# Will this change to a Trainium2 kernel pass its check?

The kernel runs 3 model parts in a row (stable3, qwenmoe, mobilellm) on the 8 cores of one Trainium2 chip. It is written with Tile and Bass and kept as a source tree under src/, which a build step joins into one file. The check builds it, runs it in the instruction-level simulator with the race detector on, and compares the outputs with a reference. The source before the change passes.

## The change

~~~diff
--- a/src/mobilellm/attend.py
+++ b/src/mobilellm/attend.py
@@ -88,6 +88,7 @@
     a = dve.inc(nc.vector.tensor_copy(out=pt[:], in_=ps[:96, 0:256].rearrange("p (s r) -> p s r", s=2)[:, :, 0:108]))
     pe.wait(nc.scalar, spread)
     b = act.inc(nc.scalar.copy(out=mem["pn"][:], in_=mem.bank[PN][:SEQ, 0:108]))
+    nc.scalar.preload_act_table(ACT.Silu)
     return a, b
 def mix(kit, shown):
     nc, mem, stream = kit.nc, kit.mem, kit.stream
--- a/src/mobilellm/out.py
+++ b/src/mobilellm/out.py
@@ -2,7 +2,7 @@
 from src.common.lines import section
 from src.mobilellm.config import ROWS_MINE, SEQ, TILES
 OUT, SUM = 3, 4
-def run(kit):
+def run(kit, upto):
     nc, mem, stream = kit.nc, kit.mem, kit.stream
     pe, dve, freed = (kit.lines[n] for n in ("pe", "dve", "freed"))
     x2, pay, sq = mem["x2"], mem["pay"], mem["sq4"]
@@ -13,6 +13,8 @@
             for k in range(TILES):
                 mm = nc.tensor.matmul(mem.bank[OUT][:rows, 64 * i:64 * i + 48], lhsT=w[:, k, first:first + rows], rhs=mix[:, k],
                                       start=k == 0, stop=k == TILES - 1)
+                if i == k == 0:
+                    stream.issue(upto, hold=(pe, pe.inc(mm)))
         stream.free(mm, "mo_o")
         freed.wait(nc.vector, stream.count_of("mo_o"))
         for i, (first, rows) in enumerate(ROWS_MINE):
--- a/src/qwenmoe/layer.py
+++ b/src/qwenmoe/layer.py
@@ -25,23 +25,18 @@
                 sec.ends(line, count, mem.bank[b])
         for t in (mem["gain2"], mem["tab16"], mem.bank[7]):
             sec.ends(lines["act"], lines["act"].total, t)
-def rest_begin(kit):
+def rest(kit, experts):
     mem, freed = kit.mem, kit.lines["freed"]
-    with section(kit, "qw_rest_begin") as sec:
-        down.seed(kit, DOWN_B, B)
-        down.matmuls(kit, "b", DOWN_B, B, experts=(0, 1))
-        for name in ("hid2", "place", "y0"):
-            sec.ends(freed, freed.total, mem[name])
-        for b in DOWN_B:
-            sec.ends(freed, freed.total, mem.bank[b])
-def rest_end(kit):
-    mem = kit.mem
-    with section(kit, "qw_rest_end") as sec:
-        done = down.matmuls(kit, "b", DOWN_B, B, experts=(2, 3))
-        counts = down.store(kit, "b", DOWN_B, B, done, mem["part2"], 1152)
+    with section(kit, f"qw_rest{experts[0]}") as sec:
+        if 0 in experts:
+            down.seed(kit, DOWN_B, B)
+        done = down.matmuls(kit, "b", DOWN_B, B, experts=experts)
+        tensors = [mem["hid2"], *(mem.bank[b] for b in DOWN_B)] + [mem["place"], mem["y0"]] * (0 in experts)
+        counts = {freed: freed.total}
+        if 3 in experts:
+            counts = down.store(kit, "b", DOWN_B, B, done, mem["part2"], 1152)
+            tensors.append(mem["part2"])
         for line, count in counts.items():
-            for name in ("hid2", "part2"):
-                sec.ends(line, count, mem[name])
-            for b in DOWN_B:
-                sec.ends(line, count, mem.bank[b])
+            for t in tensors:
+                sec.ends(line, count, t)
 
--- a/src/schedule.py
+++ b/src/schedule.py
@@ -17,8 +17,8 @@
 def loads(ins):
     b = qwenmoe_config.loads_down(ins, "b", qwenmoe_config.B)
     return (stable3_config.loads(ins) + qwenmoe_config.loads_in(ins) + qwenmoe_config.loads_down(ins, "a", qwenmoe_config.A)
-            + stable3_rest.loads(ins) + mobilellm_config.loads_project(ins) + mobilellm_config.loads_past(ins, "k") + b[:2]
-            + mobilellm_config.loads_past(ins, "v") + b[2:] + mobilellm_config.loads_out(ins) + mobilellm_config.loads_mlp(ins))
+            + stable3_rest.loads(ins) + mobilellm_config.loads_project(ins) + mobilellm_config.loads_past(ins, "k") + b[:1]
+            + mobilellm_config.loads_past(ins, "v") + b[1:3] + mobilellm_config.loads_out(ins) + b[3:] + mobilellm_config.loads_mlp(ins))
 def run(tc, ins, outs):
     kit = Kit(tc, ins, outs)
     mem = kit.mem = Arena(kit.nc)
@@ -36,23 +36,24 @@
     vectors.spread(kit)
     head.run(kit)
     x.at("h2").slots_to_all(mem["ht2"], mem["h2t"])
-    qwenmoe.run(kit, "qw_down_b1")
+    qwenmoe.run(kit, "qw_down_b0")
     x.at("y1 parts").features_to_owners(mem["gotf"], mem["part2"], MINE, hold=True)
     stable3_rest.run(kit)
     x.at("row parts").rows_to_owners((mem["got2"], mem["part2"], 0, 1152), (mem["got_o"], mem["part_o"], 0, 512))
 def third_layer(kit, mem, x):
     nc, outs = kit.nc, kit.outs
-    project.run(kit, "mo_down")
+    project.run(kit, "mo_up")
     x.at("qkv parts").sequences_to_owners(mem["gq"], mem["pq"])
     keys.run(kit)
-    qwenmoe.rest_begin(kit)
+    qwenmoe.rest(kit, (0,))
     attend.run(kit)
     x.at("mix").slots_to_all(mem["mt_all"], mem["mt"])
-    qwenmoe.rest_end(kit)
-    outputs.rows(kit, "y1a", "got2", 0, 3, 384, 5)
-    outputs.rows(kit, "y0r", "got_o", 0, 1, 512, 6)
-    out.run(kit)
+    qwenmoe.rest(kit, (1, 2))
+    outputs.rows(kit, "y1a", "got2", 0, 3, 384, 1)
+    outputs.rows(kit, "y0r", "got_o", 0, 1, 512, 7)
+    out.run(kit, "mo_down")
     x.at("h4").mine_to_all(mem["h4a"], mem["h4b"], mem["pay"], mem["ss_row"], mem["ss_all"])
+    qwenmoe.rest(kit, (3,))
     mlp.run(kit)
     x.at("rest parts").rows_to_owners((mem["got2"], mem["part2"], 1152, 2048))
     x.at("rows").to_rank0(row_pieces(mem["out0"], mem["y0"], 4, 512) + row_pieces(mem["out0"], mem["y0r"], 1, 512, 2048)
~~~

## Review

This look opens src/schedule.py: in what order do the layers, exchanges and loads stand, and which stream names bound each run?

~~~text
$ cat -n src/schedule.py | sed -n '1,80p'
1	from concourse.engine_type import EngineType
2	from src.common import consts, outputs, vectors
3	from src.common.arena import Arena
4	from src.common.exchange import Exchange, mine_pieces, row_pieces
5	from src.common.kit import Kit
6	from src.common.lines import Line
7	from src.common.stream import Stream
8	from src.mobilellm import attend, finish, keys, mlp, out, project
9	from src.mobilellm import config as mobilellm_config
10	from src.mobilellm.config import MINE
11	from src.qwenmoe import config as qwenmoe_config
12	from src.qwenmoe import head
13	from src.qwenmoe import layer as qwenmoe
14	from src.stable3 import config as stable3_config
15	from src.stable3 import layer as stable3
16	from src.stable3 import rest as stable3_rest
17	def loads(ins):
18	    b = qwenmoe_config.loads_down(ins, "b", qwenmoe_config.B)
19	    return (stable3_config.loads(ins) + qwenmoe_config.loads_in(ins) + qwenmoe_config.loads_down(ins, "a", qwenmoe_config.A)
20	            + stable3_rest.loads(ins) + mobilellm_config.loads_project(ins) + mobilellm_config.loads_past(ins, "k") + b[:2]
21	            + mobilellm_config.loads_past(ins, "v") + b[2:] + mobilellm_config.loads_out(ins) + mobilellm_config.loads_mlp(ins))
22	def run(tc, ins, outs):
23	    kit = Kit(tc, ins, outs)
24	    mem = kit.mem = Arena(kit.nc)
25	    kit.lines = {name: Line(tc, name) for name in ("xin", "tab", "vin", "small", "place", "pe", "act", "dve", "pool")}
26	    with mem.stack, tc.manual_schedule(engines={EngineType.Pool, EngineType.SP}), Exchange(kit) as x:
27	        kit.stream = Stream(kit, loads(ins))
28	        consts.embed(kit)
29	        first_layer(kit, mem, x)
30	        second_layer(kit, mem, x)
31	        third_layer(kit, mem, x)
32	def first_layer(kit, mem, x):
33	    stable3.run(kit, "qw_up31")
34	    x.at("y0 parts").rows_to_owners((mem["got1"], mem["part1"], 0, 2048))
35	def second_layer(kit, mem, x):
36	    vectors.spread(kit)
37	    head.run(kit)
38	    x.at("h2").slots_to_all(mem["ht2"], mem["h2t"])
39	    qwenmoe.run(kit, "qw_down_b1")
40	    x.at("y1 parts").features_to_owners(mem["gotf"], mem["part2"], MINE, hold=True)
41	    stable3_rest.run(kit)
42	    x.at("row parts").rows_to_owners((mem["got2"], mem["part2"], 0, 1152), (mem["got_o"], mem["part_o"], 0, 512))
43	def third_layer(kit, mem, x):
44	    nc, outs = kit.nc, kit.outs
45	    project.run(kit, "mo_down")
46	    x.at("qkv parts").sequences_to_owners(mem["gq"], mem["pq"])
47	    keys.run(kit)
48	    qwenmoe.rest_begin(kit)
49	    attend.run(kit)
50	    x.at("mix").slots_to_all(mem["mt_all"], mem["mt"])
51	    qwenmoe.rest_end(kit)
52	    outputs.rows(kit, "y1a", "got2", 0, 3, 384, 5)
53	    outputs.rows(kit, "y0r", "got_o", 0, 1, 512, 6)
54	    out.run(kit)
55	    x.at("h4").mine_to_all(mem["h4a"], mem["h4b"], mem["pay"], mem["ss_row"], mem["ss_all"])
56	    mlp.run(kit)
57	    x.at("rest parts").rows_to_owners((mem["got2"], mem["part2"], 1152, 2048))
58	    x.at("rows").to_rank0(row_pieces(mem["out0"], mem["y0"], 4, 512) + row_pieces(mem["out0"], mem["y0r"], 1, 512, 2048)
59	                          + row_pieces(mem["out1"], mem["y1a"], 3, 384))
60	    x.at("mlp parts").features_to_owners(mem["got4"], mem["part4"], MINE)
61	    nc.sync.dma_start(out=outs[0][:, :], in_=mem["out0"][:])
62	    nc.sync.dma_start(out=outs[1][:, 0:1152], in_=mem["out1"][:])
63	    outputs.rows(kit, "y1b", "got2", 1152, 2, 448, 6)
64	    x.at("rest rows").to_rank0(row_pieces(mem["out1b"], mem["y1b"], 2, 448))
65	    finish.run(kit)
66	    x.at("y2 rows").to_rank0(mine_pieces(mem["out2"], mem["y2"], MINE))
67	    nc.sync.dma_start(out=outs[1][:, 1152:], in_=mem["out1b"][:])
68	    nc.sync.dma_start(out=outs[2][:, :], in_=mem["out2"][:])
~~~

The order is shown: mo_down is issued inside project before the change, qw_down_b1 bounds qwenmoe.run, and mix stands before rest_end. Next is src/common/stream.py: what do issue, hold, free and count_of do with slots and counts?

~~~text
$ cat -n src/common/stream.py | sed -n '1,80p'
1	from dataclasses import dataclass, field
2	from src.common.arena import RING, size_of
3	from src.common.kit import BF16
4	from src.common.lines import Line
5	SEMS = 16
6	@dataclass
7	class Load:
8	    name: str
9	    shape: list
10	    pieces: object
11	    tensor: object = None
12	    ready: int = 0
13	    line: object = None
14	    after: int = -1
15	    dmas: list = field(default_factory=list)
16	class Stream:
17	    def __init__(self, kit, loads):
18	        self.kit, self.loads, self.issued, self.released = kit, loads, 0, 0
19	        self.by_name = {ld.name: ld for ld in loads}
20	        self.lines = [Line(kit.tc, f"load{i}") for i in range(SEMS)]
21	        for line in self.lines:
22	            kit.lines[line.name] = line
23	        self.freed = kit.lines["freed"] = Line(kit.tc, "freed")
24	        self.plan()
25	    def plan(self):
26	        at, spans, counts = 0, [], [0] * SEMS
27	        for i, ld in enumerate(self.loads):
28	            n = size_of(ld.shape, BF16)
29	            if at + n > RING:
30	                at = 0
31	            ld.tensor = self.kit.mem.put(f"w{i}", ld.shape, BF16, self.kit.mem.ring_at + at)
32	            ld.after = max([i - SEMS] + [k for k, (a, b) in enumerate(spans) if a < at + n and at < b])
33	            spans.append((at, at + n))
34	            at += n
35	            ld.line, ld.dmas = self.lines[i % SEMS], ld.pieces(ld.tensor)
36	            counts[i % SEMS] += 16 * len(ld.dmas)
37	            ld.ready = counts[i % SEMS]
38	        for i in range(1, len(self.loads)):
39	            self.loads[i].after = max(self.loads[i].after, self.loads[i - 1].after)
40	    def issue(self, upto, hold=None):
41	        sync = self.kit.nc.sync
42	        if hold:
43	            hold[0].wait(sync, hold[1])
44	        last = self.loads.index(self.by_name[upto])
45	        while self.issued <= last:
46	            ld = self.loads[self.issued]
47	            if ld.after >= 0:
48	                self.freed.wait(sync, ld.after + 1)
49	            for dst, src in ld.dmas:
50	                count = ld.line.inc(sync.dma_start(out=dst, in_=src), 16)
51	            assert count == ld.ready
52	            self.issued += 1
53	    def wait(self, engine, name):
54	        ld = self.by_name[name]
55	        ld.line.wait(engine, ld.ready)
56	        return ld.tensor
57	    def free(self, inst, name):
58	        assert self.loads[self.released].name == name, (name, self.loads[self.released].name)
59	        self.released += 1
60	        self.freed.inc(inst)
61	    def count_of(self, name):
62	        return self.loads.index(self.by_name[name]) + 1
63	    def begin(self):
64	        self.first = self.released, self.issued
65	    def ends(self, sec):
66	        for i in range(self.first[0], self.released):
67	            sec.ends(self.freed, i + 1, self.loads[i].tensor)
68	        for ld in self.loads[max(self.released, self.first[1]):self.issued]:
69	            sec.ends(ld.line, ld.ready, ld.tensor)
~~~

The stream keeps one freed line, frees strictly in load order, and lets a load wait on freed count after+1. The diff of src/schedule.py shows the changed load order and the later rest of expert 3. This look opens src/common/arena.py: at which offsets do the streamed slots, hid2, part2, y1a, y0r, place and the banks lie?

~~~text
$ cat -n src/common/arena.py | sed -n '1,80p'
1	from contextlib import ExitStack
2	from src.common.consts import WIDTH
3	from src.common.kit import BF16, F32
4	FIXED = {
5	    "tab32": ([128, WIDTH], F32), "tab16": ([128, WIDTH], BF16), "place": ([128, 4, 96], BF16), "minus_half": ([128, 12], F32),
6	    "stat": ([128, 64], F32), "x_all": ([96, 2560], BF16), "vec_in": ([10, 512], BF16), "rows": ([4, 864], BF16), "gates_in": ([96, 3], BF16), "vec1f": ([128, 2, 20], F32),
7	    "hid1": ([128, 7, 96], BF16), "y0": ([128, 512], BF16), "gain2": ([128, 512], BF16), "gates": ([128, 3, 96], F32),
8	    "hid2": ([128, 12, 96], BF16), "part2": ([96, 2048], BF16), "part_o": ([96, 512], BF16),
9	    "got2": ([96, 2048], BF16), "got_o": ([96, 512], BF16), "y1a": ([96, 384], BF16), "y1b": ([64, 448], BF16), "y0r": ([32, 512], BF16),
10	    "xt": ([128, 2, 48], BF16), "xg": ([128, 2, 48], BF16), "sq3": ([128, 2, 48], F32), "ga": ([128, 2], F32), "turn": ([128, 128], BF16),
11	    "gm": ([128, 2], F32), "qk": ([128, 384], BF16), "v_new": ([32, 384], BF16), "qt": ([128, 3, 4, 6], BF16),
12	    "p": ([108, 193], F32), "pb": ([108, 193], BF16), "pt": ([96, 2, 108], BF16), "dg": ([108, 108], BF16), "pn": ([6, 108], BF16),
13	    "mt": ([128, 9, 6], BF16), "mt_all": ([128, 8, 54], BF16), "x2": ([128, 2, 48], F32), "sq4": ([128, 2, 48], F32), "pay": ([128, 2, 48], BF16),
14	    "ss_row": ([1, 48], F32), "ss_all": ([8, 48], F32), "h4a": ([128, 8, 48], BF16), "h4b": ([128, 48], BF16), "rdiag": ([48, 48], F32),
15	    "r4": ([128, 48], F32), "gate4": ([128, 144], F32), "up4": ([128, 144], F32), "silu4": ([128, 144], F32), "hid4": ([128, 3, 48], BF16),
16	    "part4": ([48, 1152], BF16), "got4": ([48, 8, 144], BF16), "y2": ([48, 144], BF16), "out2": ([48, 1152], BF16),
17	    "got1": ([96, 2048], BF16), "ht2": ([128, 8, 192], BF16), "gotf": ([48, 8, 144], BF16), "gq": ([48, 1922], BF16),
18	    "out0": ([96, 2560], BF16), "out1": ([96, 1152], BF16), "out1b": ([96, 896], BF16),
19	}
20	ZONES = {
21	    "low": {
22	        "z1": (0, [96, 2560], BF16), "ht1": (5120, [128, 20, 96], BF16), "silu1": (8960, [128, 672], F32), "part1": (11648, [96, 2048], BF16),
23	        "kt": (0, [128, 18, 194], BF16), "sparse": (7008, [128, 18 * 134], BF16), "pq": (11840, [48, 1922], BF16), 
24	    },
25	    "high": {
26	        "h2": (0, [128, 512], BF16), "h2t": (1024, [128, 16, 12], BF16), "turn_parts": (1408, [128, 2, 128], F32), "sq2": (2432, [128, 512], F32),
27	        "place32": (4480, [128, 4, 96], F32),
28	        "silu2": (0, [128, 2, 288], F32), "tmp2": (2304, [128, 288], F32),
29	    },
30	}
31	RING = 112 * 1024
32	def size_of(shape, dtype):
33	    n = 4 if dtype == F32 else 2
34	    for d in shape[1:]:
35	        n *= d
36	    return -(-n // 32) * 32
37	class Arena:
38	    def __init__(self, nc):
39	        self.nc, self.stack, self.t = nc, ExitStack(), {}
40	        self.start = -(-nc.sbuf_base // 32) * 32
41	        at = 0
42	        for name, (shape, dtype) in FIXED.items():
43	            self.put(name, shape, dtype, at)
44	            at += size_of(shape, dtype)
45	        for uses in ZONES.values():
46	            for name, (offset, shape, dtype) in uses.items():
47	                self.put(name, shape, dtype, at + offset)
48	            at += max(offset + size_of(shape, dtype) for offset, shape, dtype in uses.values())
49	        self.ring_at = at
50	        self.total = at + RING
51	        self.fence = self.stack.enter_context(nc.sbuf_tensor("arena", [128, self.total // 2], BF16))
52	        self.bank = [self.stack.enter_context(nc.psum_tensor(f"bank{i}", [128, 512], F32)) for i in range(8)]
53	    def put(self, name, shape, dtype, at):
54	        self.t[name] = self.nc.alloc_sbuf_tensor_at(name, shape, dtype, offset=self.start + at)
55	        return self.t[name]
56	    def __getitem__(self, name):
57	        return self.t[name]
~~~

The arena gives got2, part2 and hid2 fixed bytes. The schedule imports outputs from src/common. This look opens src/common/outputs.py: which engines, banks and lines does rows use with its last argument?

~~~text
$ cat -n src/common/outputs.py | sed -n '1,13p'
1	from src.common.lines import section
2	def rows(kit, name, got, first, blocks, width, bank):
3	    nc, mem, pe, dve = kit.nc, kit.mem, kit.lines["pe"], kit.lines["dve"]
4	    with section(kit, f"rows_{name}") as sec:
5	        ps = mem.bank[bank]
6	        for n in range(blocks):
7	            at = first + width * n
8	            mm = nc.tensor.matmul(ps[32 * n:32 * n + 32, 0:width], lhsT=kit.c16["fold12"][:96, :], rhs=mem[got][:, at:at + width],
9	                                  start=True, stop=True, tile_position=(0, 32 * n))
10	        pe.wait(nc.vector, pe.inc(mm))
11	        done = dve.inc(nc.vector.tensor_copy(out=mem[name][:], in_=ps[:32 * blocks, 0:width]))
12	        for t in (mem[name], mem[got], mem["tab16"], ps):
13	            sec.ends(dve, done, t)
~~~

rows takes one bank. layer.py calls down.seed, matmuls and store, whose bodies are unread. This look opens src/qwenmoe/down.py: what do they wait on, increment, start and stop, and what does experts restrict?

~~~text
$ cat -n src/qwenmoe/down.py | sed -n '1,48p'
1	from src.qwenmoe.config import EXPERTS, HID
2	def pieces(cols):
3	    out = []
4	    for i, (first, width) in enumerate(cols):
5	        a = first
6	        while a < first + width:
7	            end = min(first + width, (a // 512 + 1) * 512)
8	            out.append((i, a - first, a // 512, a % 512, end - a))
9	            a = end
10	    return out
11	def seed(kit, banks, cols):
12	    nc, mem = kit.nc, kit.mem
13	    seen = set()
14	    for i, at, n, src, width in pieces(cols):
15	        nc.tensor.matmul(mem.bank[banks[i]][:96, at:at + width], lhsT=mem["place"][:, n, :], rhs=mem["y0"][:, src:src + width],
16	                         start=i not in seen, stop=False, skip_group_check=True)
17	        seen.add(i)
18	def matmuls(kit, part, banks, cols, hid_ready=None, experts=range(EXPERTS)):
19	    nc, mem, pe, stream = kit.nc, kit.mem, kit.lines["pe"], kit.stream
20	    base, done = cols[0][0], []
21	    for e in experts:
22	        load = f"qw_down_{part}{e}"
23	        w = stream.wait(nc.tensor, load)
24	        if hid_ready:
25	            kit.lines["dve"].wait(nc.tensor, hid_ready[e])
26	        last = e == EXPERTS - 1
27	        order = [(m, i) for i in range(len(cols)) for m in range(3)] if last else [(m, i) for m in range(3) for i in range(len(cols))]
28	        for m, i in order:
29	            first, width = cols[i]
30	            mm = nc.tensor.matmul(mem.bank[banks[i]][:96, 0:width], lhsT=mem["hid2"][:HID[m], 3 * e + m, :],
31	                                  rhs=w[:HID[m], m, first - base:first - base + width], start=False, stop=last and m == 2, skip_group_check=True)
32	            if last and m == 2 and i < len(cols) - 1:
33	                done.append(pe.inc(mm))
34	        stream.free(mm, load)
35	    return done
36	def store(kit, part, banks, cols, done, dst, at):
37	    nc, mem = kit.nc, kit.mem
38	    base = cols[0][0]
39	    counts = {}
40	    for i, (first, width) in enumerate(cols):
41	        eng, line, op = ((nc.vector, kit.lines["dve"], nc.vector.tensor_copy), (nc.scalar, kit.lines["act"], nc.scalar.copy))[i % 2]
42	        if i < len(cols) - 1:
43	            kit.lines["pe"].wait(eng, done[i])
44	        else:
45	            kit.lines["freed"].wait(eng, kit.stream.count_of(f"qw_down_{part}3"))
46	        a = at + first - base
47	        counts[line] = line.inc(op(out=dst[:, a:a + width], in_=mem.bank[banks[i]][:96, 0:width]))
48	    return counts
~~~

The load lists come from the config files and, for the rest of stable3, from src/stable3/rest.py. This look opens src/qwenmoe/config.py: how many loads has down b, with which names and shapes?

~~~text
$ cat -n src/qwenmoe/config.py | sed -n '1,35p'
1	from src.common.stream import Load
2	D, F = 2048, 352
3	EXPERTS = 4
4	J = 2
5	TILES = 16
6	CHUNKS = TILES // J
7	HID = [128, 128, 96]
8	GATE, UP = (0, 2), (1, 3)
9	HALVES = 2
10	STEP = CHUNKS // HALVES
11	A = [(0, 384), (384, 384), (768, 384)]
12	B = [(1152, 448), (1600, 448)]
13	DOWN_A, DOWN_B = (4, 5, 6), (5, 6)
14	def matrix(ins, name, e):
15	    return ins[f"qwenmoe_w_{name}"][e] if e < 3 else ins[f"qwenmoe_w_s{name[0]}"]
16	def loads_in(ins):
17	    out = []
18	    for e in range(EXPERTS):
19	        for name in ("gate", "up"):
20	            w = matrix(ins, name, e).rearrange("(c p j) n -> p c (j n)", p=128, j=J)
21	            for h in range(HALVES):
22	                src = w[:, STEP * h:STEP * h + STEP]
23	                out.append(Load(f"qw_{name}{e}{h}", [128, STEP, J * F], lambda t, src=src: [(t[:], src)]))
24	    return out
25	def loads_down(ins, part, cols):
26	    first, end = cols[0][0], cols[-1][0] + cols[-1][1]
27	    cuts = {"a": ((0, end - first),), "b": ((0, 512), (512, end - first))}[part]
28	    out = []
29	    for e in range(EXPERTS):
30	        w = matrix(ins, "down", e)[:, first:end]
31	        main, tail = w[0:256].rearrange("(k p) n -> p k n", p=128), w[256:352]
32	        def pieces(t, main=main, tail=tail):
33	            return [(dst[..., a:b], src[..., a:b]) for a, b in cuts for dst, src in ((t[:, 0:2, :], main), (t[:96, 2, :], tail))]
34	        out.append(Load(f"qw_down_{part}{e}", [128, 3, end - first], pieces))
35	    return out
~~~

DOWN_B is banks 5 and 6. The third layer's mobilellm loads are set in src/mobilellm/config.py. This look opens it: which names, shapes and order have its loads?

~~~text
$ cat -n src/mobilellm/config.py | sed -n '1,38p'
1	from src.common.stream import Load
2	D, MINE = 1152, 144
3	SEQ, GROUPS, HEADS, E = 6, 6, 3, 64
4	PAIRS = SEQ * GROUPS // 2
5	PITCH = 134
6	KEYS = 193
7	NEW = 96
8	TILES = 9
9	HID = 3
10	ROWS_MINE = [(0, 128), (128, 16)]
11	PROJECT = (0, 1, 2, 3, 4)
12	XT, SQ = 7, 7
13	SPARE = 4
14	KEY_FLIP = (0, 1)
15	def loads_project(ins):
16	    def pieces(t):
17	        out = []
18	        for i, (first, rows) in enumerate(ROWS_MINE):
19	            at = 0
20	            for name, width in (("q", D), ("k", 384), ("v", 384)):
21	                out.append((t[:rows, i, at:at + width], ins[f"mobilellm_w_{name}"][first:first + rows, :]))
22	                at += width
23	        return out
24	    return [Load("mo_qkv", [128, 2, 1920], pieces)]
25	def loads_past(ins, name):
26	    src = ins[f"mobilellm_{name}_past"].rearrange("b g (p h) e -> p (b g) (h e)", h=2)
27	    return [Load(f"mo_{name}", [96, 36, 128], lambda t: [(t[:], src)])]
28	def loads_out(ins):
29	    src = ins["mobilellm_w_o"].rearrange("(k p) n -> p k n", p=128)
30	    return [Load("mo_o", [128, TILES, MINE], lambda t: [(t[:], src)])]
31	def loads_mlp(ins):
32	    out = []
33	    for name in ("gate", "up"):
34	        w = ins[f"mobilellm_w_{name}"].rearrange("(r f) n -> r f n", f=MINE)
35	        main, rest = w[:, 0:128].rearrange("r p n -> p r n"), w[:, 128:MINE]
36	        out.append(Load(f"mo_{name}", [128, TILES, 384], lambda t, main=main, rest=rest: [(t[:, 0:8, :], main), (t[:, 8, :], rest)]))
37	    wd = ins["mobilellm_w_down"].rearrange("(k p) n -> p k n", p=128)
38	    return out + [Load("mo_down", [128, HID, D], lambda t: [(t[:], wd)])]
~~~

The change adds a table preload in attend.py and moves the attention between expert 0 and the pair of experts 1 and 2. This look opens the later part of src/mobilellm/attend.py: how do the mix and the run with its section ends stand?

~~~text
$ cat -n src/mobilellm/attend.py | sed -n '78,130p'
78	    diag = dve.inc(nc.vector.tensor_scalar(out=mem["dg"][:], in0=kit.c16["ident"][:108, 0:108], scalar1=p[:, NEW:NEW + 1], scalar2=st[:108, 52:53],
79	                                           op0=ALU.mult, op1=ALU.mult))
80	    dve.wait(nc.tensor, scaled)
81	    ps = mem.bank[FLIP][:].bitcast(BF16)
82	    for s in range(2):
83	        op = nc.tensor.transpose(ps[:96, 128 * s:128 * s + 108], pb[:, (NEW + 1) * s:(NEW + 1) * s + 96], kit.c16["ident"][:108, 0:108])
84	    flipped = pe.inc(op)
85	    dve.wait(nc.tensor, diag)
86	    spread = pe.inc(nc.tensor.matmul(mem.bank[PN][:SEQ, 0:108], lhsT=kit.c16["own6"][:108, :], rhs=mem["dg"][:], start=True, stop=True))
87	    pe.wait(nc.vector, flipped)
88	    a = dve.inc(nc.vector.tensor_copy(out=pt[:], in_=ps[:96, 0:256].rearrange("p (s r) -> p s r", s=2)[:, :, 0:108]))
89	    pe.wait(nc.scalar, spread)
90	    b = act.inc(nc.scalar.copy(out=mem["pn"][:], in_=mem.bank[PN][:SEQ, 0:108]))
91	    return a, b
92	def mix(kit, shown):
93	    nc, mem, stream = kit.nc, kit.mem, kit.stream
94	    dve, act, pe = kit.lines["dve"], kit.lines["act"], kit.lines["pe"]
95	    v = stream.wait(nc.tensor, "mo_v")
96	    dve.wait(nc.tensor, shown[0])
97	    ps = mem.bank[MIX]
98	    for i in range(PAIRS):
99	        for g in range(2):
100	            for s in range(2):
101	                nc.tensor.matmul(ps[64 * g:64 * g + 64, 3 * i:3 * i + 3], lhsT=v[:, 2 * i + g, E * s:E * s + E],
102	                                 rhs=mem["pt"][:, s, 6 * i + 3 * g:6 * i + 3 * g + 3], start=i == 0 and s == 0, stop=False,
103	                                 skip_group_check=True, tile_position=(0, 64 * g))
104	    act.wait(nc.tensor, shown[1])
105	    pn = mem["pn"][:].rearrange("c (b g h) -> c g b h", b=SEQ, g=6)
106	    cols = ps[:, 0:54].rearrange("p (b m h) -> p m b h", b=SEQ, m=3)
107	    for n in range(6):
108	        m, g = divmod(n, 2)
109	        mm = nc.tensor.matmul(cols[64 * g:64 * g + 64, m], lhsT=mem["v_new"][:SEQ, E * n:E * n + E], rhs=pn[:, n], start=False, stop=n >= 4,
110	                              skip_group_check=True, tile_position=(0, 64 * g))
111	    stream.free(mm, "mo_v")
112	    cols = ps[:, 0:54].rearrange("p (b m h) -> p m h b", b=SEQ, m=3)
113	    tiles = mem["mt"][:].rearrange("p (m k) b -> p m k b", m=3)
114	    out = []
115	    for g, (eng, line, copy) in enumerate(((nc.vector, dve, nc.vector.tensor_copy), (nc.scalar, act, nc.scalar.copy))):
116	        kit.lines["freed"].wait(eng, stream.count_of("mo_v"))
117	        here, there = slice(64 * g, 64 * g + 64), slice(64 - 64 * g, 128 - 64 * g)
118	        copy(out=tiles[here, :, g:g + 2, :], in_=cols[here, :, 0:3:2, :])
119	        out.append((line, line.inc(copy(out=tiles[there, :, 2 * g, :], in_=cols[here, :, 1, :]))))
120	    return out
121	def run(kit):
122	    mem = kit.mem
123	    with section(kit, "mo_attend") as sec:
124	        ready, scale = queries(kit)
125	        shown = softmax(kit, ready, scale)
126	        for line, done in mix(kit, shown):
127	            for name in ("gq", "stat", "qk", "v_new", "qt", "turn", "sparse", "kt", "p", "pb", "pt", "dg", "pn", "mt", "gain2", "tab16", "tab32", "minus_half"):
128	                sec.ends(line, done, mem[name])
129	            for b in (0, 1, 2, 3, 4, 7):
130	                sec.ends(line, done, mem.bank[b])
~~~

out.py gains a stream issue with a hold on pe. This look opens it: which waits and increments stand in it, and which later count relies on pe?

~~~text
$ cat -n src/mobilellm/out.py | sed -n '1,35p'
1	from src.common.kit import ALU
2	from src.common.lines import section
3	from src.mobilellm.config import ROWS_MINE, SEQ, TILES
4	OUT, SUM = 3, 4
5	def run(kit):
6	    nc, mem, stream = kit.nc, kit.mem, kit.stream
7	    pe, dve, freed = (kit.lines[n] for n in ("pe", "dve", "freed"))
8	    x2, pay, sq = mem["x2"], mem["pay"], mem["sq4"]
9	    mix = mem["mt_all"][:].rearrange("p r (k b) -> p k r b", b=SEQ)
10	    with section(kit, "mo_out") as sec:
11	        w = stream.wait(nc.tensor, "mo_o")
12	        for i, (first, rows) in enumerate(ROWS_MINE):
13	            for k in range(TILES):
14	                mm = nc.tensor.matmul(mem.bank[OUT][:rows, 64 * i:64 * i + 48], lhsT=w[:, k, first:first + rows], rhs=mix[:, k],
15	                                      start=k == 0, stop=k == TILES - 1)
16	        stream.free(mm, "mo_o")
17	        freed.wait(nc.vector, stream.count_of("mo_o"))
18	        for i, (first, rows) in enumerate(ROWS_MINE):
19	            op = nc.vector.tensor_tensor(out=x2[:rows, i, :], in0=mem.bank[OUT][:rows, 64 * i:64 * i + 48], in1=mem["xt"][:rows, i, :], op=ALU.add)
20	        dve.wait(nc.vector, dve.inc(op))
21	        for i, (first, rows) in enumerate(ROWS_MINE):
22	            op = nc.vector.tensor_tensor(out=sq[:rows, i, :], in0=x2[:rows, i, :], in1=x2[:rows, i, :], op=ALU.mult)
23	        squared = dve.inc(op)
24	        for i, (first, rows) in enumerate(ROWS_MINE):
25	            op = nc.vector.tensor_scalar(out=pay[:rows, i, :], in0=x2[:rows, i, :], scalar1=mem["gm"][:rows, i:i + 1], scalar2=None, op0=ALU.mult)
26	        dve.inc(op)
27	        dve.wait(nc.tensor, squared)
28	        for i, (first, rows) in enumerate(ROWS_MINE):
29	            mm = nc.tensor.matmul(mem.bank[SUM][0:1, 0:48], lhsT=kit.c32["ones"][:rows, 0:1], rhs=sq[:rows, i, :], start=i == 0, stop=i == 1)
30	        pe.wait(nc.vector, pe.inc(mm))
31	        done = dve.inc(nc.vector.tensor_copy(out=mem["ss_row"][:], in_=mem.bank[SUM][0:1, 0:48]))
32	        for name in ("mt_all", "xt", "x2", "pay", "sq4", "gm", "ss_row", "tab32"):
33	            sec.ends(dve, done, mem[name])
34	        for b in (OUT, SUM):
35	            sec.ends(dve, done, mem.bank[b])
~~~

The mlp now follows the last expert. This look opens src/mobilellm/mlp.py: which banks, loads and activation functions does it use?

~~~text
$ cat -n src/mobilellm/mlp.py | sed -n '1,65p'
1	from src.common.kit import ACT, ALU
2	from src.common.lines import section
3	from src.common.warm import warm
4	from src.mobilellm.config import D, HID, SPARE, TILES
5	GATE, UP, SUM, SCALE, DOWN = 0, 1, 2, 3, (4, 7, 2)
6	def scale(kit):
7	    nc, mem, st = kit.nc, kit.mem, kit.mem["stat"]
8	    pe, dve, pool = (kit.lines[n] for n in ("pe", "dve", "pool"))
9	    total = pe.inc(nc.tensor.matmul(mem.bank[SUM][:48, 0:1], lhsT=mem["ss_all"][:], rhs=kit.c32["ones"][:8, 0:1], start=True, stop=True))
10	    pe.wait(nc.vector, total)
11	    var = dve.inc(nc.vector.tensor_scalar(out=st[:48, 50:51], in0=mem.bank[SUM][:48, 0:1], scalar1=1.0 / D, scalar2=1e-6, op0=ALU.mult, op1=ALU.add))
12	    dve.wait(nc.gpsimd, var)
13	    rstd = pool.inc(nc.gpsimd.tensor_tensor(out=st[:48, 51:52], in0=st[:48, 50:51], in1=mem["minus_half"][:48, 0:1], op=ALU.pow))
14	    pool.wait(nc.vector, rstd)
15	    return dve.inc(nc.vector.tensor_scalar(out=mem["rdiag"][:], in0=kit.c32["ident"][:48, 0:48], scalar1=st[:48, 51:52], scalar2=None, op0=ALU.mult))
16	def run(kit):
17	    nc, mem, stream = kit.nc, kit.mem, kit.stream
18	    pe, act, dve, freed = (kit.lines[n] for n in ("pe", "act", "dve", "freed"))
19	    r3 = mem["r4"][:].rearrange("p (o t) -> p o t", o=1).broadcast_to([128, HID, 48])
20	    with section(kit, "mo_mlp") as sec:
21	        diag = scale(kit)
22	        for name, b in (("gate", GATE), ("up", UP)):
23	            w = stream.wait(nc.tensor, f"mo_{name}")
24	            for m in range(HID):
25	                for k in range(TILES):
26	                    h = mem["h4a"][:, k, :] if k < 8 else mem["h4b"][:]
27	                    mm = nc.tensor.matmul(mem.bank[b][:, 48 * m:48 * m + 48], lhsT=w[:, k, 128 * m:128 * m + 128], rhs=h,
28	                                          start=k == 0, stop=k == TILES - 1)
29	            stream.free(mm, f"mo_{name}")
30	            if name == "gate":
31	                dve.wait(nc.tensor, diag)
32	                spread = pe.inc(nc.tensor.matmul(mem.bank[SCALE][:, 0:48], lhsT=kit.c32["ones"][:48, :], rhs=mem["rdiag"][:], start=True, stop=True))
33	        pe.wait(nc.vector, spread)
34	        dve.wait(nc.vector, dve.inc(nc.vector.tensor_copy(out=mem["r4"][:], in_=mem.bank[SCALE][:, 0:48])))
35	        scaled = []
36	        for name, b in (("gate", GATE), ("up", UP)):
37	            freed.wait(nc.vector, stream.count_of(f"mo_{name}"))
38	            out = mem[f"{name}4"][:].rearrange("p (m t) -> p m t", m=HID)
39	            scaled.append(dve.inc(nc.vector.tensor_tensor(out=out, in0=mem.bank[b][:, 0:144].rearrange("p (m t) -> p m t", m=HID), in1=r3, op=ALU.mult)))
40	        dve.wait(nc.scalar, scaled[0])
41	        silu = act.inc(nc.scalar.activation(out=mem["silu4"][:], in_=mem["gate4"][:], func=ACT.Silu))
42	        act.wait(nc.vector, silu)
43	        dve.wait(nc.vector, scaled[1])
44	        hid = dve.inc(nc.vector.tensor_tensor(out=mem["hid4"][:].rearrange("p m t -> p (m t)"), in0=mem["silu4"][:], in1=mem["up4"][:], op=ALU.mult))
45	        warm(kit, SPARE, 4)
46	        w = stream.wait(nc.tensor, "mo_down")
47	        dve.wait(nc.tensor, hid)
48	        done = []
49	        for c, b in enumerate(DOWN):
50	            for m in range(HID):
51	                mm = nc.tensor.matmul(mem.bank[b][:48, 0:384], lhsT=mem["hid4"][:, m, :], rhs=w[:, m, 384 * c:384 * c + 384], start=m == 0, stop=m == HID - 1)
52	            if c < 2:
53	                done.append(pe.inc(mm))
54	        stream.free(mm, "mo_down")
55	        for c, (eng, line, copy) in enumerate(((nc.vector, dve, nc.vector.tensor_copy), (nc.scalar, act, nc.scalar.copy), (nc.vector, dve, nc.vector.tensor_copy))):
56	            if c < 2:
57	                pe.wait(eng, done[c])
58	            else:
59	                freed.wait(eng, stream.count_of("mo_down"))
60	            line.inc(copy(out=mem["part4"][:, 384 * c:384 * c + 384], in_=mem.bank[DOWN[c]][:48, 0:384]))
61	        for line in (dve, act):
62	            for name in ("h4a", "h4b", "ss_all", "stat", "minus_half", "rdiag", "r4", "gate4", "up4", "silu4", "hid4", "part4", "gain2", "tab16", "tab32"):
63	                sec.ends(line, line.total, mem[name])
64	            for b in (GATE, UP, SUM, SCALE, *DOWN):
65	                sec.ends(line, line.total, mem.bank[b])
~~~

The files out, mlp and attend show their banks. Open hazards: ring overlap and cyclic freed waits, banks 1 and 7, open banks 5 and 6, part2 and got2 order, a later mo_down. This look opens src/stable3/config.py: which loads and sizes come first?

~~~text
$ cat -n src/stable3/config.py | sed -n '1,23p'
1	from src.common.stream import Load
2	D, F = 2560, 864
3	CHUNKS, J = 5, 4
4	TILES = CHUNKS * J
5	HID = [128] * 6 + [96]
6	GATE, UP = (0, 1), (2, 3)
7	FLIP = (4, 5, 6, 7)
8	VEC = 0
9	DOWN = (4, 5, 6, 7)
10	MAIN = 2048
11	PER_LOAD = 2
12	def loads(ins):
13	    out = []
14	    for c in range(CHUNKS):
15	        for name in ("gate", "up"):
16	            w = ins[f"stable3_w_{name}"].rearrange("(c p j) n -> c p (j n)", p=128, j=J)[c]
17	            out.append(Load(f"st_{name}{c}", [128, J * F], lambda t, w=w: [(t[:], w)]))
18	    wd = ins["stable3_w_down"]
19	    for d in range(3):
20	        src = wd[256 * d:256 * d + 256, 0:MAIN].rearrange("(k p) n -> p k n", p=128)
21	        out.append(Load(f"st_down{d}", [128, PER_LOAD, MAIN], lambda t, src=src: [(t[:], src)]))
22	    out.append(Load("st_down3", [96, 1, MAIN], lambda t: [(t[:, 0, :], wd[768:864, 0:MAIN])]))
23	    return out
~~~

The ring arithmetic needs the loads of the second stable3 part. This look opens src/stable3/rest.py: which loads, banks and frees stand there?

~~~text
$ cat -n src/stable3/rest.py | sed -n '1,26p'
1	from src.common.lines import section
2	from src.common.stream import Load
3	from src.common.warm import warm
4	from src.stable3.config import HID, MAIN
5	BANK = 3
6	def loads(ins):
7	    wd = ins["stable3_w_down"]
8	    src = wd[0:768, MAIN:].rearrange("(k p) n -> p k n", p=128)
9	    return [Load("st_rest", [128, 7, 512], lambda t: [(t[:, 0:6, :], src), (t[:96, 6, :], wd[768:864, MAIN:])])]
10	def run(kit):
11	    nc, mem, lines = kit.nc, kit.mem, kit.lines
12	    dve, freed, stream = lines["dve"], lines["freed"], kit.stream
13	    with section(kit, "st_rest") as sec:
14	        w = stream.wait(nc.tensor, "st_rest")
15	        ps = mem.bank[BANK][:96, :]
16	        nc.tensor.matmul(ps, lhsT=kit.c16["eighth"][:96, 0:96], rhs=mem["x_all"][:, MAIN:], start=True, stop=False)
17	        for i in range(7):
18	            mm = nc.tensor.matmul(ps, lhsT=mem["hid1"][:HID[i], i, :], rhs=w[:HID[i], i, :], start=False, stop=i == 6)
19	        stream.free(mm, "st_rest")
20	        freed.wait(nc.vector, stream.count_of("st_rest"))
21	        done = dve.inc(nc.vector.tensor_copy(out=mem["part_o"][:], in_=ps))
22	        warm(kit, 0, 7)
23	        for name in ("x_all", "hid1", "tab16", "gain2", "part_o"):
24	            sec.ends(dve, done, mem[name])
25	        for b in (0, BANK):
26	            sec.ends(dve, done, mem.bank[b])
~~~

Does the changed kernel pass the build, the race detector and the comparison?

## Verdict

1. The change reorders loads, splits the expert rest, issues mo_down in out, moves two row folds to banks 1 and 7, and preloads Silu.
2. Ring (stream.py 27-39): b0 lies at 16896-22272, mo_v to 31488, b1 to 36864, b2 to 42240, mo_o to 44832, b3 to 50208, gate to 57120, up to 64032, mo_down to 70944. The newest earlier load that mo_down needs freed is index 29, qw_up31, so no cycle arises.
3. Frees run b0, mo_v, b1, b2, mo_o, b3, gate, up, down, which matches the new order and the assert at stream.py 58.
4. The hold in out waits for the first pe increment of that section, from a matmul that does not need mo_down. mo_down uses load line 13 alone there; stream.ends lists it for mlp.
5. Banks 5 and 6 stay open until expert 3. attend uses 0-4 and 7, out 3 and 4, rows now 1 and 7, whose users in attend and mlp are listed in ends. y1b uses bank 6 after the store's listed counts.
6. Each rest section lists the tensors it accesses; part2 columns 1152 on are stored before the rest parts exchange.
7. The scheduler's order of PE sections was not read as code; it weighs most and likely holds.

Forecast: passes.

## The check

~~~text
tile_stack_stable3_qwenmoe_mobilellm.py: 30 modules, 1298 lines
Relative error of output 0 in the simulator: 3.066e-03
Relative error of output 1 in the simulator: 4.716e-03
Relative error of output 2 in the simulator: 6.289e-03
1 passed
~~~

## What the pass rests on

The result showed that the changed kernel passes, with relative error 4.716e-03 in output 1, so the open question of section order is answered for this run alone. This patch asks whether bank 1, in place of bank 5, for the y1a fold carries the safety.

qwenmoe.rest(1, 2) leaves the sums of the seed and of experts 0 to 2 in PSUM banks 5 and 6, because matmuls in src/qwenmoe/down.py use start=False and expert 3 comes after out. outputs.rows folds y1a with start=True, so it must stay out of these banks. With bank 5 its fold replaces columns 0 to 383 of the open sums in an ordered way. Expert 3 then adds to the fold, and the store copies that mixture into part2 from column 1152 on, which should spoil output 1.

~~~diff
--- a/src/schedule.py
+++ b/src/schedule.py
@@ -49,7 +49,7 @@
     attend.run(kit)
     x.at("mix").slots_to_all(mem["mt_all"], mem["mt"])
     qwenmoe.rest(kit, (1, 2))
-    outputs.rows(kit, "y1a", "got2", 0, 3, 384, 1)
+    outputs.rows(kit, "y1a", "got2", 0, 3, 384, 5)
     outputs.rows(kit, "y0r", "got_o", 0, 1, 512, 7)
     out.run(kit, "mo_down")
     x.at("h4").mine_to_all(mem["h4a"], mem["h4b"], mem["pay"], mem["ss_row"], mem["ss_all"])
~~~

Wrong values are likely: the build and race detector likely stay silent, outputs 0 and 2 likely keep errors of 3.066e-03 and 6.289e-03, and output 1 should fail the comparison with a much larger error.

~~~text
tile_stack_stable3_qwenmoe_mobilellm.py: 30 modules, 1298 lines
Relative error of output 0 in the simulator: 3.066e-03
Relative error of output 1 in the simulator: 8.577e-01
Relative error of output 2 in the simulator: 6.289e-03
E   AssertionError: relative error 8.577120e-01 > 2e-2 in output 1
E   assert 0.8577119557273577 < 0.02
1 failed
~~~

## Why

In src/schedule.py the changed kernel folds y1a between rest(kit, (1, 2)) and rest(kit, (3,)), while PSUM banks 5 and 6 hold the seed and the sums of experts 0 to 2, not yet stored to part2. outputs.rows writes with start=True; expert 3 then continues with start=False. With y1a in bank 1 the check passed; with only that fold moved to bank 5, output 1 failed at 8.577e-01, and outputs 0 and 2 kept their errors. The runs do not isolate bank 7, the load order, the hold in out.py or the Silu preload. The y1a fold failed in bank 5 before the store of that bank's sums; it held in bank 1 before the store and, in the source before the change, in bank 5 after it.

Read before the verdict: src/schedule.py:1-80, src/common/stream.py:1-80, src/common/arena.py:1-80, src/common/outputs.py:1-13, src/qwenmoe/down.py:1-48, src/qwenmoe/config.py:1-35, src/mobilellm/config.py:1-38, src/mobilellm/attend.py:78-130, src/mobilellm/out.py:1-35, src/mobilellm/mlp.py:1-65, src/stable3/config.py:1-23, src/stable3/rest.py:1-26.
